# Will this change to a Trainium2 kernel pass its check?

The kernel runs 3 model parts in a row (whispe, codegen350, persimmon) on the 8 cores of one Trainium2 chip. It is written with Tile and Bass and kept as a source tree under src/, which a build step joins into one file. The check builds it, runs it in the instruction-level simulator with the race detector on, and compares the outputs with a reference. The source before the change passes.

## The change

~~~diff
--- a/src/common/attention.py
+++ b/src/common/attention.py
@@ -12,12 +12,13 @@
         return min(2 * b + 2, self.keys // 128) if self.causal else self.keys // 128
     def first(self, b, k):
         return max(0, 128 * k - 256 * b) if self.causal else 0
-def score_half(K, A, r, b, T):
-    S, m = K.sem, K.mem
+def score_half(K, A, r, b, T, banks=None):
+    S, m, banks = K.sem, K.mem, banks or A.score_banks
     q0 = 256 * b + 128 * T
     top = q0 + 128 if A.causal else A.keys
-    out = [m.bank(A.score_banks[h], 2 if A.keys > 512 else 1) for h in range(2)]
-    K.pe.wait_ge(S.mx, 4 * r + 2 * T)
+    out = [m.bank(banks[h], 2 if A.keys > 512 else 1) for h in range(2)]
+    if banks == A.score_banks:
+        K.pe.wait_ge(S.mx, 4 * r + 2 * T)
     spans = [(k, min(top, k + 512)) for k in range(0, top, 512)]
     for k0, k1 in spans:
         for h in range(2):
@@ -29,8 +30,8 @@
         for h in range(2):
             K.pe.matmul(out[h][:, q0:top], lhsT=m.ident[:], rhs=m.mask_qk[:], start=False, stop=True).then_inc(S.sc, 1)
     K.dve.wait_ge(S.sc, 4 * r + 2 * T + 2)
-    n = A.score_banks[1] - A.score_banks[0]
-    both = m.bank(A.score_banks[0], 2 * n).rearrange("q (h k) -> q h k", h=2)[:, :, 0:top]
+    n = banks[1] - banks[0]
+    both = m.bank(banks[0], 2 * n).rearrange("q (h k) -> q h k", h=2)[:, :, 0:top]
     K.dve.tensor_reduce(out=m.mcol[:, r % 2, T::2], in_=both, axis=AX.X, op=ALU.max, negate=True).then_inc(S.mx, 2)
 def maxima_row(K, A, r, b):
     S, m, n = K.sem, K.mem, A.piece0[r]
@@ -51,6 +52,7 @@
     if n >= 2:
         K.pe.wait_ge(S.ex, n - 1)
     diagonal = A.causal and 128 * k >= 256 * b
+    K.pe.matmul(bank[:, 0:256], lhsT=m.ident[:], rhs=m.qn[:, 0:256], start=True, stop=True)
     for h in range(2):
         at = 256 * h + f
         ins = K.pe.matmul(bank[:, at : 256 * h + 256], lhsT=m.ka[:, h, 128 * k : 128 * k + 128], rhs=m.qa[:, h, 256 * b + f : 256 * b + 256], start=True, stop=not diagonal)
--- a/src/common/vectors.py
+++ b/src/common/vectors.py
@@ -1,16 +1,14 @@
 from src.common.kit import BF, rows_of
 def quad_tables(K):
     S, m = K.sem, K.mem
-    K.pe.wait_ge(S.qe, 9)
     for a in range(4):
-        K.pe.matmul(m.bank(4 + a)[:, 0:256], lhsT=m.spread[rows_of(a)][0:4], rhs=m.vecq[rows_of(a)][0:4], start=True, stop=True).then_inc(S.tp4, 1)
+        K.pe.matmul(m.bank(a)[:, 0:256], lhsT=m.spread[rows_of(a)][0:4], rhs=m.vecq[rows_of(a)][0:4], start=True, stop=True).then_inc(S.tp4, 1)
     for a in (0, 2):
         K.act.wait_ge(S.tp4, a + 2)
-        K.act.copy(out=m.tableq[:, a : a + 2, :], in_=m.bank(4 + a, 2).rearrange("p (a c) -> p a c", a=2)[:, :, 0:256]).then_inc(S.tq4, 1)
+        K.act.copy(out=m.tableq[:, a : a + 2, :], in_=m.bank(a, 2).rearrange("p (a c) -> p a c", a=2)[:, :, 0:256]).then_inc(S.tq4, 1)
 def later_vectors(K):
     S, m = K.sem, K.mem
     out = m.bank(7).bitcast(BF)
-    K.pe.wait_ge(S.tq4, 2)
     for v in range(4):
         part = m.vecb[:, v:256:2] if v < 2 else m.vecb[:, 128 * (v - 2) : 128 * (v - 1)]
         ins = K.pe.transpose(out[:, 32 * v : 32 * v + 24], part, m.ident[0:24, 0:24])
--- a/src/schedule.py
+++ b/src/schedule.py
@@ -25,7 +25,9 @@
 def whispe_heads(K):
     A = first.HEADS
     K.act.preload_act_table_set("exp_and_others")
-    consts.warm(K, 44, 6)
+    vectors.quad_tables(K)
+    consts.warm(K, 36, 6)
+    K.pe.wait_ge(K.sem.tq4, 2)
     stats(K, 0)
     for i in (0, 1):
         norm_in.normalize(K, i)
@@ -50,15 +52,14 @@
     keep(K, 2)
     exchange.hello(K)
     tables.widen(K)
-    vectors.quad_tables(K)
     K.pe.wait_ge(K.sem.hev, 20)
     K.pe.wait_ge(K.sem.hevv, 4)
-    for T in range(2):
-        attention.score_half(K, A, 0, 0, T)
-        K.pe.wait_ge(K.sem.tq4, 2)
-        consts.warm(K, (12, 20)[T], 6)
+    attention.score_half(K, A, 0, 0, 0)
+    K.pe.wait_ge(K.sem.qe, 9)
+    consts.warm(K, 8, 4)
+    attention.score_half(K, A, 0, 0, 1, banks=(4, 6))
+    attention.maxima_row(K, A, 0, 0)
     vectors.later_vectors(K)
-    attention.maxima_row(K, A, 0, 0)
     tables.turn(K)
     K.pe.wait_ge(K.sem.aug, 12)
 def stats(K, b):
@@ -69,21 +70,23 @@
         qkv.keep(K, b, x)
 def whispe_rounds(K):
     A = first.HEADS
+    ahead = {(0, 0): (1, 0), (0, 3): (1, 1), (0, 5): (2, 0), (1, 2): (2, 1)}
     for b in range(3):
         for k in range(6):
             attention.piece(K, A, b, b, k)
             if k:
                 attention.values(K, A, b, b, k - 1)
-            if b < 2 and k in (1, 3):
-                attention.score_half(K, A, b + 1, b + 1, k // 2)
+            if (b, k) in ahead:
+                r, T = ahead[b, k]
+                attention.score_half(K, A, r, r, T)
             if b == 2 and k == 0:
                 quadnorm.combine(K, 0)
                 oproj.finish(K, 0)
-            if b == 2 and k == 2:
+            if b == 2 and k == 3:
                 quadnorm.turn(K, 0, 0)
-            if b and k == 3:
+            if b and k == 4:
                 oproj.turn(K, b - 1)
-            if b and k == 4:
+            if b and k == 5:
                 oproj.project(K, b - 1)
         if b < 2:
             attention.maxima_row(K, A, b + 1, b + 1)
@@ -92,6 +95,7 @@
             exchange.wait_hello(K)
         oproj.deal_mix(K, b)
     quadnorm.combine(K, 1)
+    consts.warm(K, 16, 0)
 def whispe_ffn(K):
     for m in range(4):
         ffn1.up(K, 0, m)
@@ -111,26 +115,22 @@
         if m == 1:
             quadnorm.turn(K, 2, 2)
     ffn1.down_first(K, 1)
+    pieces1(K, 1)
+    deal1(K, 1)
     out1.add(K, 0)
     norm2.read(K, 0)
-    pieces1(K, 1)
-    deal1(K, 1)
-    quadnorm.combine(K, 3)
-    norm2.finish(K, 0)
     for m in range(4):
         ffn1.up(K, 2, m)
         if m == 1:
-            quadnorm.turn(K, 3, 0)
+            quadnorm.combine(K, 3)
+            norm2.finish(K, 0)
+    ffn1.down_first(K, 2)
+    quadnorm.turn(K, 3, 0)
     out1.add(K, 1)
     norm2.read(K, 1)
-    ffn1.down_first(K, 2)
+    pieces1(K, 2)
     quadnorm.combine(K, 4)
     norm2.finish(K, 1)
-    pieces1(K, 2)
-    quadnorm.turn(K, 4, 1)
-    deal1(K, 2)
-    out1.send(K, 0)
-    out1.send(K, 1)
 def pieces1(K, b):
     for n, T in ffn1.PIECES:
         ffn1.down(K, b, n, T)
@@ -140,6 +140,10 @@
 def codegen(K):
     A = second.HEADS
     heads2(K, 0)
+    quadnorm.turn(K, 4, 1)
+    deal1(K, 2)
+    out1.send(K, 0)
+    out1.send(K, 1)
     ffn2.up(K, 0, 0)
     ffn2.gelu(K, 0, 0)
     heads2(K, 1)
~~~

## Review

The change moves the quad tables to banks 0 to 3, drops waits on qe and tq4, and gives score_half other banks. In what order does src/schedule.py call the parts in whispe_heads before the change?

~~~text
$ cat -n src/schedule.py | sed -n '1,80p'
1	from src.codegen350 import config as second
2	from src.codegen350 import ffn as ffn2
3	from src.codegen350 import loads as loads2
4	from src.codegen350 import norm as norm2
5	from src.codegen350 import out as out2
6	from src.codegen350 import qkv as qkv2
7	from src.codegen350 import tables
8	from src.common import attention, consts, exchange, quadnorm, stream, vectors
9	from src.common.exchange import SENT, SHARED
10	from src.persimmon import config as third
11	from src.persimmon import ffn as ffn3
12	from src.persimmon import loads as loads3
13	from src.persimmon import norm as norm3
14	from src.persimmon import out as out3
15	from src.whispe import config as first
16	from src.whispe import ffn as ffn1
17	from src.whispe import loads as loads1
18	from src.whispe import norm_in, oproj, qkv
19	from src.whispe import out as out1
20	def prelude(K):
21	    consts.vectors(K)
22	    consts.units(K)
23	    consts.masks(K)
24	    consts.first_columns(K)
25	def whispe_heads(K):
26	    A = first.HEADS
27	    K.act.preload_act_table_set("exp_and_others")
28	    consts.warm(K, 44, 6)
29	    stats(K, 0)
30	    for i in (0, 1):
31	        norm_in.normalize(K, i)
32	        norm_in.turn(K, i)
33	    consts.warm(K, 12, 6)
34	    stats(K, 1)
35	    norm_in.gain(K, 0)
36	    for i in (2, 3):
37	        norm_in.normalize(K, i)
38	        norm_in.turn(K, i)
39	    stats(K, 2)
40	    qkv.project(K, 0)
41	    norm_in.gain(K, 1)
42	    keep(K, 0)
43	    for i in (4, 5):
44	        norm_in.normalize(K, i)
45	        norm_in.turn(K, i)
46	    qkv.project(K, 1)
47	    norm_in.gain(K, 2)
48	    keep(K, 1)
49	    qkv.project(K, 2)
50	    keep(K, 2)
51	    exchange.hello(K)
52	    tables.widen(K)
53	    vectors.quad_tables(K)
54	    K.pe.wait_ge(K.sem.hev, 20)
55	    K.pe.wait_ge(K.sem.hevv, 4)
56	    for T in range(2):
57	        attention.score_half(K, A, 0, 0, T)
58	        K.pe.wait_ge(K.sem.tq4, 2)
59	        consts.warm(K, (12, 20)[T], 6)
60	    vectors.later_vectors(K)
61	    attention.maxima_row(K, A, 0, 0)
62	    tables.turn(K)
63	    K.pe.wait_ge(K.sem.aug, 12)
64	def stats(K, b):
65	    for i in (2 * b, 2 * b + 1):
66	        norm_in.stats(K, i)
67	def keep(K, b):
68	    for x in range(3):
69	        qkv.keep(K, b, x)
70	def whispe_rounds(K):
71	    A = first.HEADS
72	    for b in range(3):
73	        for k in range(6):
74	            attention.piece(K, A, b, b, k)
75	            if k:
76	                attention.values(K, A, b, b, k - 1)
77	            if b < 2 and k in (1, 3):
78	                attention.score_half(K, A, b + 1, b + 1, k // 2)
79	            if b == 2 and k == 0:
80	                quadnorm.combine(K, 0)
~~~

src/schedule.py lines 25 to 63 run tables.widen before quad_tables, score halves, later_vectors and maxima_row. The change moves quad_tables first and drops its wait for S.qe at 9 before the matmuls, which read spread and vecq. Where are spread and vecq written, and which semaphore marks those loads?

~~~text
$ cat -n src/common/consts.py | sed -n '1,61p'
1	from src.common.kit import ALU, AX, BF, F32, row, rows_of
2	def units(K):
3	    nc, m = K.nc, K.mem
4	    nc.gpsimd.memset(m.ident[:], 1.0)
5	    nc.gpsimd.affine_select(out=m.ident[:], in_=m.ident[:], pattern=[[-1, 128]], compare_op=ALU.is_equal, fill=0.0, base=0, channel_multiplier=1)
6	    nc.vector.memset(m.ones[:], 1.0)
7	    nc.vector.memset(m.half[:], -0.5)
8	    nc.vector.memset(m.sel[:], 0.0)
9	    nc.vector.tensor_reduce(out=m.s16[:], in_=m.ident[:].rearrange("k (r p) -> k p r", r=8), axis=AX.X, op=ALU.add)
10	    for T in range(2):
11	        nc.vector.tensor_copy(out=m.sel[:, T, 16 * T : 16 * T + 16], in_=m.s16[:])
12	    nc.vector.tensor_reduce(out=m.s32[:], in_=m.ident[:].rearrange("k (j t) -> k t j", j=4), axis=AX.X, op=ALU.add)
13	    for j in range(4):
14	        nc.vector.tensor_scalar(out=m.quad[:, j, :], in0=m.s32[:], scalar1=0.25, scalar2=None, op0=ALU.mult)
15	def masks(K):
16	    nc, m = K.nc, K.mem
17	    for mask, sign in ((m.mask_qk, 1), (m.mask_kq, -1)):
18	        nc.gpsimd.memset(mask[:], 0.0)
19	        nc.gpsimd.affine_select(out=mask[:], in_=mask[:], pattern=[[-sign, 128]], compare_op=ALU.is_ge, fill=-1e30, base=0, channel_multiplier=sign)
20	    pairs, unit = (t[:].rearrange("k (i e) -> k i e", e=2) for t in (m.swap, m.ident))
21	    nc.vector.tensor_scalar(out=pairs[:, :, 0], in0=unit[:, :, 1], scalar1=-1.0, scalar2=None, op0=ALU.mult)
22	    nc.vector.tensor_copy(out=pairs[:, :, 1], in_=unit[:, :, 0])
23	    for t, eng in ((m.ka, nc.gpsimd), (m.qa, nc.vector)):
24	        eng.memset(t[64:128].rearrange("p h t -> p (h t)").bitcast(F32), 0.0)
25	    nc.gpsimd.memset(m.ka[64:65, :, :], 1.0)
26	    nc.gpsimd.memset(m.v[:, :, :, 64:65], 1.0)
27	    for a in range(4):
28	        rows = rows_of(a)
29	        unit = m.ident[rows, 32 * a : 32 * a + 4][0:4].unsqueeze(2).broadcast_to([4, 4, 32])
30	        nc.gpsimd.tensor_copy(out=m.spread[rows][0:4].rearrange("p (j t) -> p j t", j=4), in_=unit)
31	def vectors(K):
32	    nc, m, ins = K.nc, K.mem, K.ins
33	    w = lambda n: ins["whispe_" + n]
34	    load = lambda dst, src: nc.scalar.dma_start(out=dst, in_=src)
35	    for at, n in ((0, "g_a"), (4, "b_a")):
36	        load(m.veca[at : at + 4, :], w(n).rearrange("(j c) -> j c", j=4))
37	    load(m.veca[8:9, 0:128], row(w("b_q")))
38	    load(m.veca[8:9, 128:256], row(w("b_k")))
39	    load(m.bv1[:], row(w("b_v")))
40	    for a, n in enumerate(("whispe_g_m", "whispe_b_m", "codegen350_g_a", "codegen350_b_a")):
41	        load(m.vecq[rows_of(a)][0:4], ins[n].rearrange("(j c) -> j c", j=4))
42	    at = 0
43	    for n in ("whispe_b_up", "codegen350_b_up", "persimmon_b_up", "persimmon_g_m", "persimmon_b_m"):
44	        src = ins[n].rearrange("(r c) -> r c", c=256)
45	        load(m.vecb[at : at + src.shape[0]], src)
46	        at += src.shape[0]
47	    for t, n in ((m.rcos, "cos"), (m.rsin, "sin")):
48	        load(t[:], ins["codegen350_" + n].rearrange("(i p) f -> p i f", p=128))
49	    load(m.bo1[:], row(w("b_o")))
50	    load(m.bd12[0:1], row(w("b_down")))
51	    load(m.bd12[32:33], row(ins["codegen350_b_down"]))
52	def first_columns(K):
53	    nc, m = K.nc, K.mem
54	    out = K.mem.bank(7).bitcast(BF)
55	    for v in range(4):
56	        part = m.veca[:, v:256:2] if v < 2 else m.veca[:, 128 * (v - 2) : 128 * (v - 1)]
57	        nc.tensor.transpose(out[:, 32 * v : 32 * v + 9], part, m.ident[0:9, 0:9])
58	    nc.vector.tensor_copy(out=m.cola[:], in_=out[:, 0:128].rearrange("p (v r) -> p v r", v=4)[:, :, 0:9])
59	def warm(K, n, bank):
60	    for _ in range(n):
61	        K.pe.matmul(K.mem.bank(bank)[:, 0:128], lhsT=K.mem.ident[:], rhs=K.mem.ident[:], start=True, stop=True)
~~~

vecq is loaded in src/common/consts.py line 41, and spread is written by gpsimd at line 30. The file shows the prelude on nc engines with no semaphore, while warm on line 61 uses K.pe. Where does the tail of src/schedule.py, from line 160, call the prelude?

~~~text
$ cat -n src/schedule.py | sed -n '160,239p'
160	    attention.values(K, A, 3, 1, 3)
161	    ffn2.mixed(K, 1)
162	    ffn2.down_first(K, 1)
163	    ffn2.turn_mix(K, 1)
164	    pieces2(K, 1)
165	    out1.send(K, 2)
166	    ffn2.wait_pieces(K)
167	    attention.score_half(K, A, 4, 0, 0)
168	    attention.score_half(K, A, 4, 0, 1)
169	    attention.maxima_row(K, A, 4, 0)
170	    out2.add(K, 1)
171	    norm3.read(K)
172	    attention.piece(K, A, 4, 0, 0)
173	    attention.piece(K, A, 4, 0, 1)
174	    quadnorm.combine(K, 5)
175	    norm3.finish(K)
176	    attention.values(K, A, 4, 0, 0)
177	    attention.values(K, A, 4, 0, 1)
178	    ffn2.mixed(K, 0)
179	    quadnorm.turn(K, 5, 2)
180	    ffn2.turn_mix(K, 0)
181	    ffn2.gelu(K, 0, 1)
182	    ffn2.down_first(K, 0)
183	    pieces2(K, 0)
184	    out2.send(K, 1)
185	def heads2(K, b):
186	    qkv2.project(K, b)
187	    qkv2.take(K, b)
188	    qkv2.rotate(K, b)
189	    qkv2.turn_values(K, b)
190	def pieces2(K, b):
191	    for n in range(2):
192	        for T in range(2):
193	            ffn2.down(K, b, n, T)
194	        ffn2.deal(K, b, n)
195	def persimmon(K):
196	    norm3.gain(K)
197	    for m in range(8):
198	        ffn3.up(K, m)
199	        if m % 2:
200	            ffn3.relu(K, m - 1)
201	            ffn3.relu(K, m)
202	        if m == 2:
203	            out2.add(K, 0)
204	            out2.send(K, 0)
205	    K.sp.wait_ge(K.sem.r_h[5], exchange.HERE)
206	    landed_rows(K, K.sp, (0, 1, 2), K.sem.got0)
207	    landed_rows(K, K.pool, (3, 4), K.sem.got1)
208	    for n in range(4):
209	        for T in range(2):
210	            ffn3.down_first(K, n, T)
211	            if n and T:
212	                out3.add(K, n - 1)
213	                out3.send(K, n - 1)
214	            if n >= 2 and T:
215	                out3.landed_on(K, K.dve, n - 2)
216	            ffn3.down(K, n, T)
217	    out3.add(K, 3)
218	    out3.send(K, 3)
219	def landed_rows(K, eng, folds, got):
220	    for f in folds:
221	        eng.wait_ge(K.sem.r_y[f], SHARED)
222	    eng.nop().then_inc(got, 1)
223	def finish(K):
224	    S = K.sem
225	    K.pool.wait_ge(S.sent, 23 * SENT)
226	    K.pool.wait_ge(S.sent_p0, 6 * SENT)
227	    K.pool.wait_ge(S.sent_p1, 4 * SENT)
228	    out3.landed_on(K, K.dve, 2)
229	    out3.landed_on(K, K.act, 3)
230	    K.pool.nop().then_inc(S.fin, 1)
231	    K.act.nop().then_inc(S.fin, 1)
232	def weights(K):
233	    stream.stream(K, 0, loads1.first_loads(K))
234	    stream.stream(K, first.load("wo0"), loads1.loads(K))
235	    stream.stream(K, second.load("wq"), loads2.loads(K))
236	    stream.stream(K, third.load("wu0"), loads3.loads(K))
237	def layers(K):
238	    S, m = K.sem, K.mem
239	    prelude(K)
~~~

The attention file is changed in score_half and piece. Which banks do scores, pieces and values use in src/common/attention.py, and what does each engine wait for before it overwrites them?

~~~text
$ cat -n src/common/attention.py | sed -n '1,80p'
1	from dataclasses import dataclass
2	from src.common.kit import ACT, ALU, AX, BF, block, heads
3	SCALE = 0.125
4	@dataclass(frozen=True)
5	class Attention:
6	    keys: int
7	    causal: bool
8	    piece0: dict
9	    score_banks: tuple
10	    mix_bank: int
11	    def chunks(self, b):
12	        return min(2 * b + 2, self.keys // 128) if self.causal else self.keys // 128
13	    def first(self, b, k):
14	        return max(0, 128 * k - 256 * b) if self.causal else 0
15	def score_half(K, A, r, b, T):
16	    S, m = K.sem, K.mem
17	    q0 = 256 * b + 128 * T
18	    top = q0 + 128 if A.causal else A.keys
19	    out = [m.bank(A.score_banks[h], 2 if A.keys > 512 else 1) for h in range(2)]
20	    K.pe.wait_ge(S.mx, 4 * r + 2 * T)
21	    spans = [(k, min(top, k + 512)) for k in range(0, top, 512)]
22	    for k0, k1 in spans:
23	        for h in range(2):
24	            last = not A.causal and k1 == top
25	            ins = K.pe.matmul(out[h][:, k0:k1], lhsT=m.qn[heads(h), q0 : q0 + 128], rhs=m.kn[heads(h), k0:k1], start=True, stop=not A.causal or k1 < top)
26	            if last:
27	                ins.then_inc(S.sc, 1)
28	    if A.causal:
29	        for h in range(2):
30	            K.pe.matmul(out[h][:, q0:top], lhsT=m.ident[:], rhs=m.mask_qk[:], start=False, stop=True).then_inc(S.sc, 1)
31	    K.dve.wait_ge(S.sc, 4 * r + 2 * T + 2)
32	    n = A.score_banks[1] - A.score_banks[0]
33	    both = m.bank(A.score_banks[0], 2 * n).rearrange("q (h k) -> q h k", h=2)[:, :, 0:top]
34	    K.dve.tensor_reduce(out=m.mcol[:, r % 2, T::2], in_=both, axis=AX.X, op=ALU.max, negate=True).then_inc(S.mx, 2)
35	def maxima_row(K, A, r, b):
36	    S, m, n = K.sem, K.mem, A.piece0[r]
37	    out = m.bank(4 + n % 2).bitcast(BF)[64:65, 0:512]
38	    K.pe.wait_ge(S.mx, 4 * r + 4)
39	    if n >= 2:
40	        K.pe.wait_ge(S.ex, n - 1)
41	    for i in range(4):
42	        ins = K.pe.transpose(out[:, 128 * i : 128 * i + 128], m.mcol[:, r % 2, i : i + 1], m.ident[:])
43	    ins.then_inc(S.mr, 1)
44	    K.act.wait_ge(S.mr, r + 1)
45	    K.act.copy(out=m.qa[64:65, :, block(b)], in_=out.rearrange("o (h q) -> o h q", h=2)).then_inc(S.mq, 1)
46	def piece(K, A, r, b, k):
47	    S, m, n, f = K.sem, K.mem, A.piece0[r] + k, A.first(b, k)
48	    bank = m.bank(4 + n % 2)
49	    if k == 0:
50	        K.pe.wait_ge(S.mq, r + 1)
51	    if n >= 2:
52	        K.pe.wait_ge(S.ex, n - 1)
53	    diagonal = A.causal and 128 * k >= 256 * b
54	    for h in range(2):
55	        at = 256 * h + f
56	        ins = K.pe.matmul(bank[:, at : 256 * h + 256], lhsT=m.ka[:, h, 128 * k : 128 * k + 128], rhs=m.qa[:, h, 256 * b + f : 256 * b + 256], start=True, stop=not diagonal)
57	        if diagonal:
58	            ins = K.pe.matmul(bank[:, at : at + 128], lhsT=m.ident[:], rhs=m.mask_kq[:], start=False, stop=True)
59	    ins.then_inc(S.s2, 1)
60	    K.act.wait_ge(S.s2, n + 1)
61	    if n >= 4:
62	        K.act.wait_ge(S.av, n - 3)
63	    both = bank.rearrange("k (h q) -> k h q", h=2)
64	    K.act.activation(out=m.pT[:, n % 4, :, f:256], in_=both[:, :, f:256], func=ACT.Exp, scale=SCALE).then_inc(S.ex, 1)
65	def values(K, A, r, b, k):
66	    S, m, n = K.sem, K.mem, A.piece0[r] + k
67	    bank = m.bank(A.mix_bank)
68	    K.pe.wait_ge(S.ex, n + 1)
69	    if k == 0 and r:
70	        K.pe.wait_ge(S.mix, r)
71	        if r == 4:
72	            K.pe.wait_ge(S.mg, 4)
73	    for T in range(2):
74	        if A.causal and 128 * k >= 256 * b + 128 * (T + 1):
75	            continue
76	        for h in range(2):
77	            ins = K.pe.matmul(
78	                bank[:, 65 * (2 * T + h) : 65 * (2 * T + h) + 65], lhsT=m.pT[:, n % 4, h, 128 * T : 128 * T + 128], rhs=m.v[:, k, h, :],
79	                start=(k, T, h) == (0, 0, 0), stop=k == A.chunks(b) - 1, skip_group_check=True,
80	            )
~~~

Lines 160 to 239 of src/schedule.py end at prelude(K). Hazards so far: bank reuse by quad_tables, warm and scores; qn read in piece. How does layers continue, and does a barrier follow the prelude?

~~~text
$ cat -n src/schedule.py | sed -n '237,252p'
237	def layers(K):
238	    S, m = K.sem, K.mem
239	    prelude(K)
240	    done = {(S.got0, 1): [K.y0[:, :]], (S.got1, 1): [K.y1[:, :]], **{(S.got2[n], 1): [K.y2[n][:, :]] for n in range(4)}, (S.fin, 2): [*(t[:] for t in m.placed), m.psum[:]]}
241	    with K.tc.tile_critical(name="layers", done=done):
242	        weights(K)
243	        whispe_heads(K)
244	        whispe_rounds(K)
245	        whispe_ffn(K)
246	        codegen(K)
247	        persimmon(K)
248	        finish(K)
249	    K.sp.dma_start(out=K.outs[0][:, :], in_=K.y0[:, :])
250	    K.sp.dma_start(out=K.outs[1][:, :], in_=K.y1[:, :])
251	    for n in range(4):
252	        K.sp.dma_start(out=K.outs[2][:, 512 * n : 512 * n + 512], in_=K.y2[n][:, :])
~~~

src/schedule.py line 241 puts all programs in one tile_critical, with the prelude before it and no explicit barrier. How does the library describe tile_critical, so as to decide whether earlier quad_tables can read vecq and spread before their writes land?

~~~text
$ grep -rnE tile_critical docs
(library or docs, not printed)
~~~

The grep pointed to docs/trainium-docs/programming-models/02-tile.md, lines 118, 128 and 140, for critical sections with and without done. What do lines 116 to 170 say an engine waits for at entry when done is given?

~~~text
$ cat -n docs/trainium-docs/programming-models/02-tile.md | sed -n '116,172p'
(library or docs, not printed)
~~~

Line 153 of that page says that, with done=, Tile holds a body instruction back until previous work on what it accesses is done, so Tile orders the prelude's vecq and spread. Among the body's own instructions the ordering is left to the kernel (line 169): does src/whispe/qkv.py leave qn or kn complete before score_half, now that the qe wait follows its first half?

~~~text
$ cat -n src/whispe/qkv.py | sed -n '1,44p'
1	from src.common.kit import ACT, block, halves_first, heads
2	from src.common.stream import landed
3	from src.whispe.config import load
4	from src.whispe.norm_in import wait_chunk
5	def bank_qk(K, b):
6	    return K.mem.bank(4 + b % 2)
7	def bank_v(K, b):
8	    return K.mem.bank(6 + b % 2)[:, 0:256]
9	def project(K, b):
10	    S, m, o = K.sem, K.mem, bank_qk(K, b)
11	    if b == 2:
12	        K.pe.wait_ge(S.qe, 3)
13	    for x, (w, name) in enumerate(((m.wq1, "wq"), (m.wk1, "wk"))):
14	        K.pe.wait_ge(*landed(K, load(name)))
15	        for c in range(8):
16	            if x == 0:
17	                wait_chunk(K, b, c)
18	            ins = K.pe.matmul(o[:, 256 * x : 256 * x + 256], lhsT=w[:, c, :], rhs=m.h1[:, c, block(b)], start=c == 0, stop=c == 7)
19	        ins.then_inc(S.q, 1)
20	    K.pe.wait_ge(*landed(K, load("wv")))
21	    for T in range(2):
22	        out, at = bank_v(K, b)[:, 128 * T : 128 * T + 128], 256 * b + 128 * T
23	        K.pe.matmul(out, lhsT=m.ones[0:1, 0:128], rhs=m.bv1[:], start=True, stop=False)
24	        for c in range(8):
25	            ins = K.pe.matmul(out, lhsT=m.h1[:, c, at : at + 128], rhs=m.wv1[:, c, :], start=False, stop=c == 7)
26	    ins.then_inc(S.q, 1)
27	def keep(K, b, x):
28	    S, m = K.sem, K.mem
29	    K.act.wait_ge(S.q, 3 * b + max(x + 1, 2))
30	    if x == 2:
31	        K.act.copy(out=m.v[:, 2 * b : 2 * b + 2, :, 0:64], in_=bank_v(K, b).rearrange("p (T h c) -> p T h c", T=2, h=2)).then_inc(S.qe, 1)
32	        return
33	    dst, apart = ((m.qn, m.qa), (m.kn, m.ka))[x]
34	    bias = m.cola[:, 2 + x, 8:9]
35	    out = dst[:, block(b)]
36	    src = bank_qk(K, b)[:, 256 * x : 256 * x + 256]
37	    if x == 0:
38	        out, src = halves_first(out), src.rearrange("q (s T p) -> q s T p", s=8, T=2)
39	    K.act.activation(out=out, in_=src, func=ACT.Identity, bias=bias).then_inc(S.qe, 1)
40	    if b == 0:
41	        K.pool.wait_ge(S.pw1, 6)
42	    K.pool.wait_ge(S.qe, 3 * b + x + 1)
43	    for h in range(2):
44	        K.pool.tensor_copy(out=apart[0:64, h, block(b)], in_=dst[heads(h), block(b)]).then_inc(S.aug, 1)
~~~

src/whispe/qkv.py line 39 makes qe 8 the count after the third kn block and line 31 makes 9 the count after its v; the first score half now precedes the qe wait. Who increments hev and hevv, which PE still awaits there, and who lists the score banks?

~~~text
$ grep -rnE 'hev|score_banks|mix_bank|HEADS|bank\(' src
src/schedule.py:26:    A = first.HEADS
src/schedule.py:54:    K.pe.wait_ge(K.sem.hev, 20)
src/schedule.py:55:    K.pe.wait_ge(K.sem.hevv, 4)
src/schedule.py:71:    A = first.HEADS
src/schedule.py:141:    A = second.HEADS
src/common/arena.py:63:    def bank(self, i, n=1):
src/common/consts.py:54:    out = K.mem.bank(7).bitcast(BF)
src/common/consts.py:61:        K.pe.matmul(K.mem.bank(bank)[:, 0:128], lhsT=K.mem.ident[:], rhs=K.mem.ident[:], start=True, stop=True)
src/common/vectors.py:6:        K.pe.matmul(m.bank(4 + a)[:, 0:256], lhsT=m.spread[rows_of(a)][0:4], rhs=m.vecq[rows_of(a)][0:4], start=True, stop=True).then_inc(S.tp4, 1)
src/common/vectors.py:9:        K.act.copy(out=m.tableq[:, a : a + 2, :], in_=m.bank(4 + a, 2).rearrange("p (a c) -> p a c", a=2)[:, :, 0:256]).then_inc(S.tq4, 1)
src/common/vectors.py:12:    out = m.bank(7).bitcast(BF)
src/common/fold.py:4:    S, m, out = K.sem, K.mem, K.mem.bank(6)[:, 0:256]
src/common/fold.py:19:    K.dve.tensor_tensor(out=m.y[:, f, :], in0=m.bank(6)[:, 0:256], in1=residual, op=ALU.add).then_inc(S.yq, 1)
src/common/quadnorm.py:4:def chain_bank(K, q):
src/common/quadnorm.py:5:    return K.mem.bank(7 if q < 3 else 6)
src/common/quadnorm.py:16:    K.pe.matmul(chain_bank(K, q)[:, 256:258], lhsT=m.quad[:].rearrange("k j t -> k (j t)"), rhs=m.mv[:, q, :], start=True, stop=True).then_inc(S.cmo, 1)
src/common/quadnorm.py:19:    mom = chain_bank(K, q)[:, 256:258]
src/common/quadnorm.py:39:    out = chain_bank(K, q).bitcast(BF)[:, 640:896]
src/common/attention.py:9:    score_banks: tuple
src/common/attention.py:10:    mix_bank: int
src/common/attention.py:19:    out = [m.bank(A.score_banks[h], 2 if A.keys > 512 else 1) for h in range(2)]
src/common/attention.py:32:    n = A.score_banks[1] - A.score_banks[0]
src/common/attention.py:33:    both = m.bank(A.score_banks[0], 2 * n).rearrange("q (h k) -> q h k", h=2)[:, :, 0:top]
src/common/attention.py:37:    out = m.bank(4 + n % 2).bitcast(BF)[64:65, 0:512]
src/common/attention.py:48:    bank = m.bank(4 + n % 2)
src/common/attention.py:67:    bank = m.bank(A.mix_bank)
src/common/attention.py:84:    rows = m.bank(A.mix_bank)[:, 0:260].rearrange("q (g c) -> q g c", g=4)
src/common/ffn.py:4:    return K.mem.bank(t % 4 // 2)[:, 256 * (t % 2) : 256 * (t % 2) + 256]
src/common/ffn.py:22:            K.mem.bank(2 + d % 4), lhsT=l[:, 128 * T : 128 * T + 128], rhs=r[:, 512 * n : 512 * n + 512],
src/common/ffn.py:33:    (K.act.copy if T == 0 else K.dve.tensor_copy)(out=dst, in_=K.mem.bank(2 + d % 4)).then_inc((S.ea, S.ev)[T], 1)
src/common/sems.py:3:    st pw1 nrm tr hev hevv
src/whispe/config.py:4:HEADS = Attention(keys=768, causal=False, piece0={0: 0, 1: 6, 2: 12}, score_banks=(0, 2), mix_bank=6)
src/whispe/norm_in.py:23:    return K.mem.bank(2 * (b % 2), 2).bitcast(BF).rearrange("p (c t) -> p c t", c=8)
src/whispe/norm_in.py:28:        K.pe.wait_ge(S.hev, 8)
src/whispe/norm_in.py:44:            K.dve.tensor_scalar(out=out, in0=src, scalar1=g, scalar2=bias, op0=ALU.mult, op1=ALU.add).then_inc(S.hevv, 1)
src/whispe/norm_in.py:46:            K.act.activation(out=out, in_=src, func=ACT.Identity, scale=g, bias=bias).then_inc(S.hev, 1)
src/whispe/norm_in.py:49:        K.pe.wait_ge(K.sem.hev, 8 * b + c + 1)
src/whispe/norm_in.py:51:        K.pe.wait_ge(K.sem.hevv, c - 3)
src/whispe/norm_in.py:53:        K.pe.wait_ge(K.sem.hev, 16 + c + 1)
src/whispe/qkv.py:6:    return K.mem.bank(4 + b % 2)
(57 lines in all)
~~~

The grep showed hev and hevv raised in src/whispe/norm_in.py by ACT and DVE gains, before keep(K, 2), so they cannot cover the third kn block; src/whispe/config.py line 4 gives 768 keys, not causal. Does tables.widen in src/codegen350/tables.py hold a PE wait ahead of the first score half?

~~~text
$ cat -n src/codegen350/tables.py | sed -n '1,26p'
1	from src.codegen350.config import AUG0
2	from src.common.kit import BF
3	def widen(K):
4	    S, m = K.sem, K.mem
5	    K.pool.wait_ge(S.aug, AUG0)
6	    for x, raw in enumerate((m.rcos, m.rsin)):
7	        K.pool.memset(m.wide[:, x], 1.0 - x).then_inc(S.t2, 1)
8	        K.pool.wait_ge(S.t2, x + 1)
9	        for h in range(2):
10	            for e in range(2):
11	                ins = K.pool.tensor_copy(out=m.wide[:, x, :, 64 * h + e : 64 * h + 32 : 2], in_=raw[:])
12	    ins.then_inc(S.t2, 1)
13	def turn(K):
14	    S, m = K.sem, K.mem
15	    out = m.bank(7).bitcast(BF)
16	    K.pe.wait_ge(S.t2, 3)
17	    K.pe.wait_ge(S.colv, 1)
18	    for x in range(2):
19	        for i in range(4):
20	            at = 512 * x + 128 * i
21	            ins = K.pe.transpose(out[:, at : at + 128], m.wide[:, x, i, :], m.ident[:])
22	    ins.then_inc(S.tab, 1)
23	    K.dve.wait_ge(S.tab, 1)
24	    for x, table in enumerate((m.cos, m.sin)):
25	        ins = K.dve.tensor_copy(out=table[:], in_=out[:, 512 * x : 512 * x + 512])
26	    ins.then_inc(S.colv, 1)
~~~

tables.widen puts its instructions on K.pool, so it gives PE no wait before the first score half. exchange.hello is the other step between keep(K, 2) and that half. Does src/common/exchange.py make PE wait for qe or anything after it?

~~~text
$ cat -n src/common/exchange.py | sed -n '1,16p'
1	from src.common.kit import CORES
2	HERE, SHARED, SENT = 16, 32, 16
3	def hello(K):
4	    K.pool.remote_sem_update_broadcast(K.sem.hello, K.sem.sent, bir_kernel_barrier=CORES)
5	def wait_hello(K):
6	    K.pool.wait_ge(K.sem.hello, HERE)
7	def _send(K, dst, src, arrival, sent, **pattern):
8	    K.pool.remote_dma_broadcast_einops(dst, src, remote_sem=arrival, local_sem=sent, **pattern)
9	def gather(K, dst, src, arrival):
10	    _send(K, dst, src, arrival, K.sem.sent, repeat="R p f -> S p R f")
11	def deal_tokens(K, dst, src, arrival):
12	    _send(K, dst, src, arrival, K.sem.sent, rearrange="R (S p) T c -> S (T p) R c")
13	def deal_rows(K, dst, src, arrival, sent):
14	    _send(K, dst, src, arrival, sent, rearrange="R (S p) T f -> S (R p) T f")
15	def place_rows(K, dst, src, arrival):
16	    _send(K, dst, src, arrival, K.sem.sent, repeat="R (j t) c -> S (R t) (j c)", sizes={"j": 4})
~~~

hello is on K.pool. The hev and hevv waits are the other guard: in src/whispe/norm_in.py, what do ACT and DVE count, and where do they stand before the third kn block's write?

~~~text
$ cat -n src/whispe/norm_in.py | sed -n '1,53p'
1	from src.common.kit import ACT, ALU, BF, EPS, block
2	from src.common.stream import landed
3	from src.whispe.config import load
4	def stats(K, i):
5	    S, m = K.sem, K.mem
6	    st, mv, rstd = m.stat1[:, i], m.mv1[:, i, :], m.rstd1[:, i : i + 1]
7	    K.dve.wait_ge(*landed(K, load(f"x{i}")))
8	    for g in range(2):
9	        ins = K.dve.bn_stats(out=st[:, g, :], in_=m.x[:, i, 512 * g : 512 * g + 512])
10	    ins.then_inc(S.dv, 1)
11	    K.dve.wait_ge(S.dv, 2 * i + 1)
12	    K.dve.bn_aggr(out=mv, in_=st.rearrange("p g s -> p (g s)")).then_inc(S.dv, 1)
13	    K.dve.wait_ge(S.dv, 2 * i + 2)
14	    K.dve.tensor_scalar(out=rstd, in0=mv[:, 1:2], scalar1=EPS, scalar2=None, op0=ALU.add).then_inc(S.st, 1)
15	    K.pool.wait_ge(S.st, i + 1)
16	    K.pool.tensor_tensor(out=rstd, in0=rstd, in1=m.half[:], op=ALU.pow).then_inc(S.pw1, 1)
17	def normalize(K, i):
18	    S, m = K.sem, K.mem
19	    K.dve.wait_ge(S.pw1, i + 1)
20	    x = m.x[:, i, :]
21	    K.dve.tensor_scalar(out=x, in0=x, scalar1=m.mv1[:, i, 0:1], scalar2=m.rstd1[:, i : i + 1], op0=ALU.subtract, op1=ALU.mult).then_inc(S.nrm, 1)
22	def turned(K, b):
23	    return K.mem.bank(2 * (b % 2), 2).bitcast(BF).rearrange("p (c t) -> p c t", c=8)
24	def turn(K, i):
25	    S, m, b = K.sem, K.mem, i // 2
26	    K.pe.wait_ge(S.nrm, i + 1)
27	    if b == 2 and i % 2 == 0:
28	        K.pe.wait_ge(S.hev, 8)
29	    for c in range(8):
30	        j, u = divmod(c, 2)
31	        at = 128 * (i % 2)
32	        ins = K.pe.transpose(turned(K, b)[:, c, at : at + 128], m.x[:, i, 256 * j + u : 256 * (j + 1) : 2], m.ident[:])
33	    ins.then_inc(S.tr, 1)
34	def gain(K, b):
35	    S, m = K.sem, K.mem
36	    engines = (K.act,) if b < 2 else (K.act, K.dve)
37	    for eng in engines:
38	        eng.wait_ge(S.tr, 2 * b + 2)
39	    for c in range(8):
40	        j, u = divmod(c, 2)
41	        g, bias = m.cola[:, u, j : j + 1], m.cola[:, u, 4 + j : 5 + j]
42	        out, src = m.h1[:, c, block(b)], turned(K, b)[:, c, :]
43	        if b == 2 and c >= 4:
44	            K.dve.tensor_scalar(out=out, in0=src, scalar1=g, scalar2=bias, op0=ALU.mult, op1=ALU.add).then_inc(S.hevv, 1)
45	        else:
46	            K.act.activation(out=out, in_=src, func=ACT.Identity, scale=g, bias=bias).then_inc(S.hev, 1)
47	def wait_chunk(K, b, c):
48	    if b < 2:
49	        K.pe.wait_ge(K.sem.hev, 8 * b + c + 1)
50	    elif c >= 4:
51	        K.pe.wait_ge(K.sem.hevv, c - 3)
52	    else:
53	        K.pe.wait_ge(K.sem.hev, 16 + c + 1)
~~~

hev reaches 20 with ACT gain(K, 2), before keep(K, 2); those files give PE no wait for kn blocks 1 and 2 before half 0. What does the check report for half 0 reading kn?

## Verdict

1. The change moves quad_tables and the qe 9 wait. Previously vectors.py line 4 made PE wait qe 9 before both first score halves; now the wait follows half 0.
2. HEADS has 768 keys and is not causal (whispe/config.py line 4), so half 0 reads all of kn (attention.py line 25). ACT writes kn block b in qkv.py line 39: qe reaches 5 for block 1 and 8 for block 2.
3. Before half 0, PE has qe 3 (qkv.py line 12), hev 20 and hevv 4. These last two come from norm_in.gain(2): hev from its ACT part, ahead of keep 1 and keep 2 on ACT, and hevv from its DVE part. hello and widen run on Pool; mx is awaited at 0. Among the critical section's own instructions waits are manual, so nothing orders ACT's writes of kn blocks 1 and 2 with PE's read: this should fire.
4. Half 1 in banks 4 to 7 is after qe 9; maxima_row awaits mx 4 before bank 4, and later_vectors follows it on bank 7. These bank uses are closed.
5. quad_tables: Tile orders the prelude; PE awaits tq4 before banks 0 to 3 are reused. That closes quad_tables.
6. The qn read in piece follows qe 9 in whispe_rounds. That closes the qn read in piece there.
7. The warm on bank 0 follows mx 12 (maxima_row).
8. Open: an unwritten kn read could be reported first; the V matmuls likely let the write finish, leaving a race.

Forecast: data race.

## The check

~~~text
tile_stack_whispe_codegen350_persimmon.py: 32 modules, 1302 lines
E   concourse.bass_interp.WorkerRaceCondition: Worker process crashed during simulation: 1 (exit code 1), 2 (exit code 1), 3 (exit code 1), 4 (exit code 1), 5 (exit code 1), 6 (exit code 1), 7 (exit code 1), 8 (exit code 1)
E   Worker 1 raised bass_rust.RaceCondition: Single-core race (core 0)
E   READ(timed_kernel/kn_145) without proper synchronization with prior op WRITE(timed_kernel/kn_145) which is Activation instruction #46, but this READ is only synchronized with Activation instructions through #44.
E   Prior Instruction I-697 : ACT Activation wait:S[q]>=5 out=[dt.bfloat16@timed_kernel/kn_145_set+256:[[768, 128], [1, 256]]] in=[dt.float32@banks_set+2816:[[4096, 128], [1, 256]], dt.float32@timed_kernel/cola_131_set+35:[[36, 128], [1, 1]], 1, 0] func=ActivationFunctionType.Identity  update:S[qe]++1 layer=timed_kernel
E   Current Instruction I-778 :  PE Matmult wait:S[mx]>=0 out=[dt.float32@banks_set:[[4096, 128], [1, 512]]] in=[dt.bfloat16@timed_kernel/kn_145_set:[[768, 64], [1, 512]], dt.bfloat16@timed_kernel/qn_144_set:[[768, 64], [1, 128]]] start_tensor_calc=True stop_tensor_calc=True tile_size=(64, 128) tile_position=(0, 0)  layer=timed_kernel
E   Prior WRITE AP: PhysicalAccessPattern(ap=[[768, 128], [1, 256]], offset=256, dtype=dt.bfloat16, dynamic_ap_info=None, memref='timed_kernel/kn_145', memsetref='timed_kernel/kn_145_set', shape_register=None, bass_ap=None)
E   Current READ AP: PhysicalAccessPattern(ap=[[768, 64], [1, 512]], offset=0, dtype=dt.bfloat16, dynamic_ap_info=None, memref='timed_kernel/kn_145', memsetref='timed_kernel/kn_145_set', shape_register=None, bass_ap=None)
E   Shadow view of prior WRITE:373
E   Shadow view of current READ:409
E   Prior Instruction Traceback:
E     File "test_sim_stack_whispe_codegen350_persimmon.py", line 1161, in test_tile_stack_whispe_codegen350_persimmon
E       _rtest()
E     File "test_sim_stack_whispe_codegen350_persimmon.py", line 867, in test_tile_stack_whispe_codegen350_persimmon
E       _ret = tile_stack_whispe_codegen350_persimmon_kernel(tc, ins, outs)
E     File "src/main.py:23, in tile_stack_whispe_codegen350_persimmon_kernel
E       schedule__layers(K)
E     File "src/schedule.py:247, in schedule__layers
E       schedule__whispe_heads(K)
E     File "src/schedule.py:50, in schedule__whispe_heads
E       schedule__keep(K, 1)
E     File "src/schedule.py:70, in schedule__keep
E       whispe_qkv__keep(K, b, x)
E     File "src/whispe/qkv.py:39, in whispe_qkv__keep
E       K.act.activation(out=out, in_=src, func=common_kit__ACT.Identity, bias=bias).then_inc(S.qe, 1)
E   Current Instruction Traceback:
E     File "test_sim_stack_whispe_codegen350_persimmon.py", line 1161, in test_tile_stack_whispe_codegen350_persimmon
E       _rtest()
E     File "test_sim_stack_whispe_codegen350_persimmon.py", line 867, in test_tile_stack_whispe_codegen350_persimmon
E       _ret = tile_stack_whispe_codegen350_persimmon_kernel(tc, ins, outs)
E     File "src/main.py:23, in tile_stack_whispe_codegen350_persimmon_kernel
E       schedule__layers(K)
E     File "src/schedule.py:247, in schedule__layers
E       schedule__whispe_heads(K)
E     File "src/schedule.py:57, in schedule__whispe_heads
E       common_attention__score_half(K, A, 0, 0, 0)
E     File "src/common/attention.py:26, in common_attention__score_half
E       ins = K.pe.matmul(out[h][:, k0:k1], lhsT=m.qn[common_kit__heads(h), q0 : q0 + 128], rhs=m.kn[common_kit__heads(h), k0:k1], start=True, stop=not A.causal or k1 < top)
E   caused by RuntimeError: in instruction I-778: OpDebugInfo(OpDebugInfoData { op_name: None, tensorizer_id: None, filename: Some("tile_stack_whispe_codegen350_persimmon.py"), lineno: Some(174), bass_funcname: Some("common_attention__score_half"), kernel_name: Some("test_tile_stack_whispe_codegen350_persimmon:timed_kernel"), 
E   (The other workers' errors are in this exception's `raised`, and on stderr.)
1 failed
~~~

## Finding the cause

The check reported a race: PE's half 0 read of kn, I-778, is unordered with ACT's write of kn block 1, I-697, from qkv.py line 39. A patch must leave no other count broken by the moved steps: where are sent, sent_p0 and sent_p1 awaited in src?

~~~text
$ grep -rnE 'sent\b|sent_p' src
src/schedule.py:229:    K.pool.wait_ge(S.sent, 23 * SENT)
src/schedule.py:230:    K.pool.wait_ge(S.sent_p0, 6 * SENT)
src/schedule.py:231:    K.pool.wait_ge(S.sent_p1, 4 * SENT)
src/common/ffn.py:27:def keep(K, i, n, T, dst, sent=()):
src/common/ffn.py:30:    for gate in sent:
src/common/ffn.py:34:def deal(K, i, n, dst, src, arrival, sent):
src/common/ffn.py:38:    deal_rows(K, dst, src, arrival, sent)
src/common/exchange.py:4:    K.pool.remote_sem_update_broadcast(K.sem.hello, K.sem.sent, bir_kernel_barrier=CORES)
src/common/exchange.py:7:def _send(K, dst, src, arrival, sent, **pattern):
src/common/exchange.py:8:    K.pool.remote_dma_broadcast_einops(dst, src, remote_sem=arrival, local_sem=sent, **pattern)
src/common/exchange.py:10:    _send(K, dst, src, arrival, K.sem.sent, repeat="R p f -> S p R f")
src/common/exchange.py:12:    _send(K, dst, src, arrival, K.sem.sent, rearrange="R (S p) T c -> S (T p) R c")
src/common/exchange.py:13:def deal_rows(K, dst, src, arrival, sent):
src/common/exchange.py:14:    _send(K, dst, src, arrival, sent, rearrange="R (S p) T f -> S (R p) T f")
src/common/exchange.py:16:    _send(K, dst, src, arrival, K.sem.sent, repeat="R (j t) c -> S (R t) (j c)", sizes={"j": 4})
src/common/sems.py:14:    sent sent_p0 sent_p1 got0 got1 got20 got21 got22 got23 fin
src/whispe/ffn.py:34:    sent = [(S.sent_p0, 32)] if b == 2 and n == 0 else []
src/whispe/ffn.py:35:    ffn.keep(K, b, n, T, mem.part[:, b % 2, T, 512 * n : 512 * n + 512], sent)
src/whispe/ffn.py:38:    ffn.deal(K, b, n, mem.pe[:, b, :, half], mem.part[:, b % 2, :, half], S.r_p[b][n], (S.sent_p0, S.sent_p1)[b % 2])
src/persimmon/ffn.py:46:    sent = [(S.sent_p0, 96), (S.sent_p1, 64)] if n == 0 else []
src/persimmon/ffn.py:48:    ffn.keep(K, BLOCK, n, T, part[:, T, cols], sent)
src/persimmon/ffn.py:52:        deal_rows(K, landing(K, n), part[:, :, cols], S.r_l[n], S.sent)
src/codegen350/ffn.py:48:    sent = [((S.sent_p0, 64), (S.sent_p1, 32))[b]] if n == 0 else []
src/codegen350/ffn.py:49:    ffn.keep(K, i, n, T, mem.part[:, b, T, 512 * n : 512 * n + 512], sent)
src/codegen350/ffn.py:52:    ffn.deal(K, i, n, mem.pe[:, b, :, half], mem.part[:, b, :, half], S.r_p[i][n], (S.sent_p0, S.sent_p1)[b])
~~~

The grep showed sent_p0 awaited in whispe/ffn.py, and both sent_p0 and sent_p1 in codegen350/ffn.py, in persimmon/ffn.py and in src/schedule.py lines 230 and 231; whispe block 2 asks 32 of sent_p0, the count of deal1 block 0's two sends. The moved deal1 keeps that order. Does a wait at qe 8 before half 0 cure the kn race?

The message names PE Matmult I-778, half 0 of round 0 (attention.py line 26), reading kn columns 0 to 511, and ACT's I-697, keep(K, 1) in whispe/qkv.py line 39, writing kn at offset 256. ACT raises qe once per keep, so kn block 1 is done at qe 5 and block 2 at qe 8. The change removed the qe 9 wait from quad_tables and put it in schedule.py after the first score half. PE then reaches that half with qe 3 from project(K, 2) and hev 20, both raised on ACT ahead of keep(K, 1), and hevv 4, raised by DVE in gain(K, 2); mx is awaited at 0. A wait at qe 8 before half 0 covers qn and kn; half 1 keeps qe 9, which also covers the last v read from PSUM.

~~~diff
--- a/src/schedule.py
+++ b/src/schedule.py
@@ -54,6 +54,7 @@
     tables.widen(K)
     K.pe.wait_ge(K.sem.hev, 20)
     K.pe.wait_ge(K.sem.hevv, 4)
+    K.pe.wait_ge(K.sem.qe, 8)
     attention.score_half(K, A, 0, 0, 0)
     K.pe.wait_ge(K.sem.qe, 9)
     consts.warm(K, 8, 4)
~~~

The kn race should be cured: half 0 starts once qe is 8, and the warm and half 1 still await qe 9. No other conflict was found in the moved steps, so the kernel likely passes; the unopened out and norm files leave some doubt.

~~~text
tile_stack_whispe_codegen350_persimmon.py: 32 modules, 1303 lines
Relative error of output 0 in the simulator: 3.332e-03
Relative error of output 1 in the simulator: 4.742e-03
Relative error of output 2 in the simulator: 5.638e-03
1 passed
~~~

## Why

In src/schedule.py the change put PE's wait for qe 9 after the first score half of round 0; before, it stood in quad_tables, ahead of both halves. That half reads all of kn, which ACT writes in src/whispe/qkv.py line 39, raising qe. Of the waits left ahead of it, qe 3 reaches no further than block 0, and hev 20 and hevv 4 count the gains of norm_in.py. The run raised RaceCondition: PE's read I-778 was unordered with ACT's write I-697 of kn block 1. Adding only a PE wait for qe 8 before that half made the check pass; no run tests a lower count.

In these runs, the first score half raced when PE awaited ACT's third kn write (qe 8 or more) only after that half, and held when PE awaited it ahead.

Read before the verdict: src/schedule.py:1-80, src/common/consts.py:1-61, src/schedule.py:160-239, src/common/attention.py:1-80, src/schedule.py:237-252, docs/trainium-docs/programming-models/02-tile.md:116-172, src/whispe/qkv.py:1-44, src/codegen350/tables.py:1-26, src/common/exchange.py:1-16, src/whispe/norm_in.py:1-53.
